# Will this change to a Trainium2 kernel pass its check?

The kernel runs 3 model parts in a row (internvit, dcn, santa) on the 8 cores of one Trainium2 chip. It is written with Tile and Bass and kept as a source tree under src/, which a build step joins into one file. The check builds it, runs it in the instruction-level simulator with the race detector on, and compares the outputs with a reference. The source before the change passes.

## The change

~~~diff
--- a/src/dcn/finish.py
+++ b/src/dcn/finish.py
@@ -22,7 +22,8 @@
     f.dve.wait(out)
     sm = f.dve.tick(nc.vector.bn_stats(d.st3[:, b, :], d.y1[:, b, :]))
     f.act.wait(t)
-    return sm, f.act.tick(nc.scalar.copy(d.y1T[:, :, 64 * b : 64 * b + 64], bank[:, :, 1::2]))
+    tokens = d.y1TB[:] if b == 2 else d.y1TA[:, :, 64 * b : 64 * b + 64]
+    return sm, f.act.tick(nc.scalar.copy(tokens, bank[:, :, 1::2]))
 def run(k, d, m, s):
     nc, pp = k.nc, k.arena.pp
     with k.flows.section("dcn_finish") as f:
@@ -44,12 +45,13 @@
         deep(1, ready)
         token_block(k, f, d, 0, spare[0], out[0])
         _, y = token_block(k, f, d, 1, spare[2], out[1])
+        f.finish(y, d.y1TA)
         ready = normalize(k, f, d, "B")
         deep(2, ready)
         f.pe.wait(y)
         sm, ym = token_block(k, f, d, 2, spare[1], out[2])
         f.finish(sm, d.st3)
-        f.finish(ym, d.y1T, pp[2])
+        f.finish(ym, d.y1TB, pp[2])
         z = deep(3, ready)
         f.finish(out[3], d.y1, pp[0], d.gn, d.bb, k.c.eps5, *(getattr(d, n + h) for n in ("xp", "stall", "mv", "rs") for h in "AB"))
         f.finish(z, d.h2allA, d.h2allB, k.stream.slot("d23"))
--- a/src/dcn/plan.py
+++ b/src/dcn/plan.py
@@ -47,6 +47,7 @@
     "h2A": ([256], BF16, 43008),
     "h2B": ([256], BF16, 43520),
     "y1": ([4, 256], BF16, 40960),
-    "y1T": ([2, 192], BF16, 49152),
+    "y1TA": ([2, 128], BF16, 49152),
+    "y1TB": ([2, 64], BF16, 49664),
 }
 
--- a/src/santa/down.py
+++ b/src/santa/down.py
@@ -24,11 +24,11 @@
             f.finish(f.pe.tick(warm(k, pp[2][:, 0, :], 24)), pp[2], k.c.ones)
         for b, (n, y2) in enumerate(((128, s.y2a), (64, s.y2b))):
             t, o = slice(b * P, b * P + n), pp[i][:n, b, 0:P]
-            shares = [got[:, r, t] for r in range(8)] + [d.y1T[:, i, t]]
+            shares = [got[:, r, t] for r in range(8)] + [(d.y1TA, d.y1TB)[b][:, i, :]]
             z = f.pe.tick(accumulate(k, o, ((x, k.c.ident[:]) for x in shares)))
             f.dve.wait(z)
             m = f.dve.tick(nc.vector.tensor_add(y2[:n, i, :], o, s.bd[:n, i * P : (i + 1) * P]))
             f.finish(m, y2)
         f.finish(m, s.bd, pp[i])
-        f.finish(z, got, d.y1T, k.c.ident)
+        f.finish(z, got, d.y1TA, d.y1TB, k.c.ident)
 
--- a/src/santa/mlp.py
+++ b/src/santa/mlp.py
@@ -14,7 +14,7 @@
         f.sp.wait(hid[-1])
         share(k, f, vm, "B", pp[3], None, None)
         f.finish(norm.last, pp[2], s.mv, s.yall, s.st3all)
-        f.finish(norm.h[15], s.tt, s.rs, k.c.eps5)
+        f.finish(norm.h[15], s.tt, s.rs, s.rsb, k.c.eps5)
         f.finish(hid[-1], pp[0], pp[1], s.hid, k.tail.cols)
         f.end(s.h, k.c.ones, k.c.identf, *(k.stream.slot(f"su{j}") for j in range(4)), lanes=("pe",))
 def run_down(k, s, vm):
--- a/src/santa/plan.py
+++ b/src/santa/plan.py
@@ -13,6 +13,7 @@
     "st3all": ([8, 3, 6], F32, 12288),
     "tt": ([4, 192], F32, 16384),
     "h": ([16, 192], BF16, 19456),
+    "rsb": ([192], F32, 25600),
     "hid": ([8, 192], BF16, 27136),
     "mv": ([3, 2], F32, 30208),
     "rs": ([3], F32, 30240),
--- a/src/santa/up.py
+++ b/src/santa/up.py
@@ -19,9 +19,15 @@
         k, f, s, nc = self.k, self.f, self.s, self.k.nc
         t = s.tt[:, j % 4, :]
         f.dve.wait(self.spread, self.h.get(j - 4))
-        m = f.dve.tick(nc.vector.tensor_tensor(t, s.yall[:, j // 2, j % 2, :], self.rows[:, 0, 0:192], ALU.subtract))
+        m = self.last = f.dve.tick(nc.vector.tensor_tensor(t, s.yall[:, j // 2, j % 2, :], self.rows[:, 0, 0:192], ALU.subtract))
         f.dve.wait(m)
-        m = self.last = f.dve.tick(nc.vector.tensor_tensor(t, t, self.rows[:, 1, 0:192], ALU.mult))
+        if j % 2 and j > 1:
+            f.pool.wait(m, self.rsb)
+            m = f.pool.tick(nc.gpsimd.tensor_tensor(t, t, s.rsb[:], ALU.mult))
+        else:
+            m = self.last = f.dve.tick(nc.vector.tensor_tensor(t, t, self.rows[:, 1, 0:192], ALU.mult))
+        if j == 1:
+            self.rsb = f.dve.tick(nc.vector.tensor_copy(s.rsb[:], self.rows[:, 1, 0:192]))
         f.act.wait(m)
         self.h[j] = f.act.tick(nc.scalar.activation(s.h[:, j, :], t, ACT.Identity, bias=k.tail.col(cfg.N + "b_m", j), scale=k.tail.col(cfg.N + "g_m", j)))
 def up(k, f, s, norm, banks):
--- a/src/schedule.py
+++ b/src/schedule.py
@@ -12,7 +12,7 @@
     v, m, d, s = setup(k)
     pp, tiles = k.arena.pp, arrivals(v, m, d, s)
     att = Attend(k, v, (pp[0], pp[3]), [pp[2][:, i, :] for i in range(2)], [pp[1][:, i, :] for i in range(2)])
-    with k.x.line(len(tiles) + 2, [t[:] for t in tiles]) as line:
+    with k.x.line(len(tiles) + 3, [t[:] for t in tiles]) as line:
         internvit(k, line, v, m, d, s, att)
         dcn(k, line, m, d, s)
         tokens(k, line, m, d, s)
@@ -41,8 +41,9 @@
         line.gather(stall, st, "R p b c -> S p R b c")
         line.gather(h2all, h2, "R p c -> S p R c")
     finish.run(k, d, m, s)
+    line.gather(s.yall[:, :, :, 0:128], d.y1TA, "R p m t -> S p R m t")
     line.gather(s.st3all, d.st3, "R p b c -> S p R b c")
-    line.gather(s.yall, d.y1T, "R p m t -> S p R m t")
+    line.gather(s.yall[:, :, :, 128:192], d.y1TB, "R p m t -> S p R m t")
     for every, half in ((s.every1a, 0), (s.every1b, 1)):
         line.to_first(lambda r: every[:, r], d.y1[:, 2 * half : 2 * half + 2], every)
 def tokens(k, line, m, d, s):
~~~

## Review

The diff splits d.y1T into d.y1TA and d.y1TB, adds s.rsb, and raises the first argument of k.x.line from len(tiles) + 2 to len(tiles) + 3. Where in src/ are y1T, yall, line( and gather( defined and used, and does any reader of y1T remain outside the hunks?

~~~text
$ grep -rnE 'y1T|yall|def line|def gather|\.gather\(|\.line\(|def setup|def arrivals|def to_first|class Line|def finish|def end' src
src/internvit/norm2.py:40:    def finish(self):
src/schedule.py:15:    with k.x.line(len(tiles) + 2, [t[:] for t in tiles]) as line:
src/schedule.py:21:    line.gather(v.mrall, v.mr, "R p c -> S p R c")
src/schedule.py:31:    line.gather(d.yT, m.y0A, "R p k j -> S p R k j")
src/schedule.py:37:        line.gather(x1all, x1h, "R p m c -> S p R m c")
src/schedule.py:41:        line.gather(stall, st, "R p b c -> S p R b c")
src/schedule.py:42:        line.gather(h2all, h2, "R p c -> S p R c")
src/schedule.py:44:    line.gather(s.st3all, d.st3, "R p b c -> S p R b c")
src/schedule.py:45:    line.gather(s.yall, d.y1T, "R p m t -> S p R m t")
src/dcn/plan.py:50:    "y1T": ([2, 192], BF16, 49152),
src/dcn/finish.py:25:    return sm, f.act.tick(nc.scalar.copy(d.y1T[:, :, 64 * b : 64 * b + 64], bank[:, :, 1::2]))
src/dcn/finish.py:52:        f.finish(ym, d.y1T, pp[2])
src/common/flow.py:25:    def finish(self, mark, *tensors):
src/common/flow.py:27:    def end(self, *tensors, lanes=ENGINES):
src/common/exchange.py:5:class Line:
src/common/exchange.py:11:    def gather(self, out, mine, pattern, **wait):
src/common/exchange.py:16:        self.gather(flags, flag, "R p c -> S p R c", block_collective=True)
src/common/exchange.py:27:    def to_first(self, slot, mine, every):
src/common/exchange.py:43:    def line(self, n, outs):
src/setup.py:11:def setup(k):
src/setup.py:29:def arrivals(v, m, d, s):
src/setup.py:30:    return [v.mrall, v.gotA, v.gotB, *(getattr(m, n + h) for n in "hg" for h in "AB"), d.yT, d.flags, d.x1allA, d.d2gotA, d.x1allB, d.d2gotB, d.stallA, d.stallB, d.h2allA, d.h2allB, s.st3all, s.yall, s.every0, s.every1a, s.every1b, s.got0, s.got1, s.every2a, s.every2b]
src/santa/down.py:27:            shares = [got[:, r, t] for r in range(8)] + [d.y1T[:, i, t]]
src/santa/down.py:33:        f.finish(z, got, d.y1T, k.c.ident)
src/santa/mlp.py:16:        f.finish(norm.last, pp[2], s.mv, s.yall, s.st3all)
src/santa/plan.py:10:    "yall": ([8, 2, 192], BF16, 0),
src/santa/up.py:22:        m = f.dve.tick(nc.vector.tensor_tensor(t, s.yall[:, j // 2, j % 2, :], self.rows[:, 0, 0:192], ALU.subtract))
~~~

The grep listed the y1T lines in schedule.py:45, dcn/plan.py:50, dcn/finish.py:25 and 52, and santa/down.py:27 and 33, all inside hunks, and Line and gather sit in src/common/exchange.py. How do Line and k.x.line (line 43) use the count n, the outs list and the semaphores, and does gather depend on a whole-tile out from the outs list?

~~~text
$ cat -n src/common/exchange.py | sed -n '1,75p'
1	from contextlib import contextmanager
2	from concourse import mybir
3	from concourse.replica_groups import get_cc_xor_peer_info, get_hbm_peer
4	from src.common.types import CORES, GROUPS
5	class Line:
6	    def __init__(self, tc, cc):
7	        self.tc, self.cc, self.used = tc, cc, 0
8	    def _sem(self):
9	        self.used += 1
10	        return self.cc.sems[self.used - 1]
11	    def gather(self, out, mine, pattern, **wait):
12	        sem = self._sem()
13	        inc = self.cc.remote_dma_broadcast_einops(out[:], mine[:], remote_sem=sem, repeat=pattern)
14	        self.cc.wait_inc(sem, inc, acquire=[out[:]], **wait)
15	    def meet(self, flags, flag):
16	        self.gather(flags, flag, "R p c -> S p R c", block_collective=True)
17	    def swap(self, out, mine, pattern):
18	        sem = self._sem()
19	        inc = self.cc.remote_dma_broadcast_einops(out[:], mine[:], remote_sem=sem, rearrange=pattern)
20	        self.cc.wait_inc(sem, inc, acquire=[out[:]])
21	    def to_sibling(self, out, mine):
22	        sem = self._sem()
23	        for arm in self.tc.SwitchCoreId([mybir.EngineType.Pool], n=128):
24	            peer = get_hbm_peer(arm.pa)
25	            self.cc.remote_dma(out, mine, remote_sem=sem, pid=peer.peer_pid, routing_id=peer.peer_routing_id, dma_engine_mask=peer.peer_dma_mask)
26	        self.cc.wait_inc(sem, 16, acquire=[out])
27	    def to_first(self, slot, mine, every):
28	        sem = self._sem()
29	        route = lambda core, rank, node: get_cc_xor_peer_info(core, rank, node_id_4=node)
30	        total = sum(bin(route(r, r, 0).peer_dma_mask).count("1") for r in range(1, CORES))
31	        self.tc.nc.sync.dma_start(out=slot(0), in_=mine)
32	        for arm in self.tc.SwitchCoreId([mybir.EngineType.Pool], n=128):
33	            rank = arm.logical % CORES
34	            if rank:
35	                to = route(arm.logical, rank, arm.node_id_4)
36	                self.cc.remote_dma(slot(rank), mine, remote_sem=sem, pid=to.peer_pid, routing_id=to.peer_routing_id, dma_engine_mask=to.peer_dma_mask)
37	            else:
38	                self.cc.wait_inc(sem, total, acquire=[every[:]])
39	class Exchange:
40	    def __init__(self, k):
41	        self.k = k
42	    @contextmanager
43	    def line(self, n, outs):
44	        with self.k.tc.collective(replica_groups=GROUPS, sems=n, shared_outs=outs) as cc:
45	            yield Line(self.k.tc, cc)
~~~

Line.gather takes one semaphore per use, sends with remote_dma_broadcast_einops(out[:], mine[:]) and acquires out[:]; line() passes n and outs to tc.collective. From the schedule.py hunks: what is the order of sends and waits around finish.run, and how many semaphores does the schedule take in all against len(tiles) + 3?

~~~text
$ cat -n src/schedule.py | sed -n '1,75p'
1	from src.common.types import P
2	from src.dcn import cross0, cross1, finish, weights
3	from src.internvit import enter, half_b, ln1
4	from src.internvit import mlp as vmlp
5	from src.internvit.attend import Attend
6	from src.outputs import store
7	from src.santa import config as santa
8	from src.santa import mlp as smlp
9	from src.santa.down import reduce
10	from src.setup import arrivals, setup
11	def run(k):
12	    v, m, d, s = setup(k)
13	    pp, tiles = k.arena.pp, arrivals(v, m, d, s)
14	    att = Attend(k, v, (pp[0], pp[3]), [pp[2][:, i, :] for i in range(2)], [pp[1][:, i, :] for i in range(2)])
15	    with k.x.line(len(tiles) + 2, [t[:] for t in tiles]) as line:
16	        internvit(k, line, v, m, d, s, att)
17	        dcn(k, line, m, d, s)
18	        tokens(k, line, m, d, s)
19	def internvit(k, line, v, m, d, s, att):
20	    ln1.statistics(k, v)
21	    line.gather(v.mrall, v.mr, "R p c -> S p R c")
22	    enter.run(k, v, att)
23	    enter.to_owners(line, v.mixa, v.gotA)
24	    half_b.run(k, v, m, att)
25	    enter.to_owners(line, v.mixb, v.gotB)
26	    line.to_sibling(m.hA[:, 1], m.hA[:, 0])
27	    vmlp.first(k, v, m)
28	    line.to_sibling(m.hB[:, 1], m.hB[:, 0])
29	    line.to_sibling(m.gA[:], m.sA[:])
30	    vmlp.total(k, m, "A")
31	    line.gather(d.yT, m.y0A, "R p k j -> S p R k j")
32	    vmlp.second_up(k, m, lambda f: weights.load_rows(k, f, d, (s.bd, santa.N + "b_down")), lambda f: weights.fold(k, f), d.flag)
33	    line.meet(d.flags, d.flag)
34	def dcn(k, line, m, d, s):
35	    cross0.run(k, d)
36	    for x1all, x1h, d2got, d2p in ((d.x1allA, d.x1hA, d.d2gotA, d.d2pA), (d.x1allB, d.x1hB, d.d2gotB, d.d2pB)):
37	        line.gather(x1all, x1h, "R p m c -> S p R m c")
38	        line.swap(d2got, d2p, "R p s c -> s p R c")
39	    cross1.run(k, d)
40	    for stall, st, h2all, h2 in ((d.stallA, d.stA, d.h2allA, d.h2A), (d.stallB, d.stB, d.h2allB, d.h2B)):
41	        line.gather(stall, st, "R p b c -> S p R b c")
42	        line.gather(h2all, h2, "R p c -> S p R c")
43	    finish.run(k, d, m, s)
44	    line.gather(s.st3all, d.st3, "R p b c -> S p R b c")
45	    line.gather(s.yall, d.y1T, "R p m t -> S p R m t")
46	    for every, half in ((s.every1a, 0), (s.every1b, 1)):
47	        line.to_first(lambda r: every[:, r], d.y1[:, 2 * half : 2 * half + 2], every)
48	def tokens(k, line, m, d, s):
49	    smlp.run_up(k, s, m)
50	    store(k, s, "0a")
51	    store(k, s, "1")
52	    line.to_sibling(m.gB[:], m.sB[:])
53	    vmlp.total(k, m, "B")
54	    smlp.run_down(k, s, m)
55	    line.swap(s.got0, s.part0, "R p s t -> s p R t")
56	    line.to_first(lambda r: s.every0[:, r], m.y0r[:], s.every0)
57	    line.swap(s.got1, s.part1, "R p s t -> s p R t")
58	    store(k, s, "0b")
59	    for i in range(2):
60	        reduce(k, s, d, i)
61	        for every, n, y2 in ((s.every2a, P, s.y2a), (s.every2b, 64, s.y2b)):
62	            line.to_first(lambda r: every[0:n, r, i], y2[0:n, i], every)
63	    store(k, s, "2")
~~~

Lines 43-63 show finish.run, then the st3all send, then yall; the loop over reduce uses every2a and every2b twice, and the y1TA send would now come first. A core could then write a peer's s.yall before its B half is ended, so the question from schedule.py line 12: where does setup place the plans, and which tiles lie under yall?

~~~text
$ cat -n src/setup.py | sed -n '1,45p'
1	from types import SimpleNamespace
2	from src.common import consts
3	from src.common.params import Pack
4	from src.dcn import config as dcn
5	from src.dcn import plan as dplan
6	from src.internvit import config as vit
7	from src.internvit import plan as vplan
8	from src.santa import config as santa
9	from src.santa import plan as splan
10	SLOTS = [*range(19), 0, 1, 9]
11	def setup(k):
12	    sem, ins = k.tc.alloc_semaphore, k.ins
13	    some = lambda name, n: [sem(f"{name}{i}") for i in range(n)]
14	    k.sems = SimpleNamespace(x=some("x", 8), own=some("own", 2), w=some("w", 3), early=sem("early"), late=sem("late"), tail=sem("tail"))
15	    consts.make(k)
16	    k.stream.plan(vit.loads(ins) + dcn.loads(ins) + santa.loads(ins), SLOTS)
17	    place, over = k.arena.place, k.arena.over_slots
18	    v, m, d, s = place("vit", vplan.ENTER), place("mlp", vplan.MLP), place("dcn", dplan.PLACES), place("santa", splan.PLACES)
19	    more = [(d, place("dcn2", dplan.LATER)), (d, over("dcn3", dplan.OVER_UP, 2, 4)), (d, over("dcn4", dplan.OVER_C0, 10))]
20	    more += [(s, over("santa2", splan.OVER_UP, 2, 4)), (s, over("rows0", splan.ROWS_Y0A, 11)), (s, over("rows1", splan.ROWS_Y0B, 6))]
21	    more += [(s, over("rows2", splan.ROWS_Y1A, 7)), (s, over("rows4", splan.ROWS_Y1B, 12)), (s, over("rows3", splan.ROWS_Y2, 10))]
22	    for layer, tensors in more:
23	        vars(layer).update(vars(tensors))
24	    k.early = Pack(k, vit.EARLY, v.pk0, v.cols0, v.cols0b)
25	    k.late = Pack(k, vit.LATE, v.pk1, v.cols1, v.cols1b)
26	    k.tail = Pack(k, dcn.COLUMNS + santa.COLUMNS, d.pk2, d.cols2)
27	    k.pid, k.spid = k.nc.vector.partition_id(), k.nc.sync.partition_id()
28	    return v, m, d, s
29	def arrivals(v, m, d, s):
30	    return [v.mrall, v.gotA, v.gotB, *(getattr(m, n + h) for n in "hg" for h in "AB"), d.yT, d.flags, d.x1allA, d.d2gotA, d.x1allB, d.d2gotB, d.stallA, d.stallB, d.h2allA, d.h2allB, s.st3all, s.yall, s.every0, s.every1a, s.every1b, s.got0, s.got1, s.every2a, s.every2b]
~~~

Lines 44-45 of schedule.py show that the old order sent st3 and then y1T after finish.run. Only the last lines of src/dcn/plan.py are in the diff: at which offsets and sizes do the dcn tiles lie, and which of them overlap bytes 0 to 6144 (yall), 25600 (rsb), or 49152 (y1TA) if the base is the same?

~~~text
$ cat -n src/dcn/plan.py | sed -n '1,60p'
1	from src.common.types import BF16, F32
2	PLACES = {
3	    "yT": ([8, 8, 64], BF16, 0),
4	    "x1hA": ([2, 256], BF16, 49152),
5	    "own": ([8, 2, 64], BF16, 55296),
6	    "x1A": ([2, 256], F32, 57344),
7	    "x1B": ([2, 256], F32, 63488),
8	    "x1hB": ([2, 256], BF16, 65536),
9	    "h1A": ([2, 256], BF16, 66560),
10	    "gn": ([256], BF16, 69632),
11	    "bn": ([256], BF16, 70144),
12	    "bd3": ([256], BF16, 70656),
13	    "bb": ([256], F32, 71168),
14	    "pk2": ([128], BF16, 72192),
15	    "cols2": ([47], F32, 72448),
16	    "stallA": ([8, 2, 6], F32, 76512),
17	    "stallB": ([8, 2, 6], F32, 76896),
18	    "st3": ([3, 6], F32, 77280),
19	    "stA": ([2, 6], F32, 77376),
20	    "stB": ([2, 6], F32, 77440),
21	    "mvA": ([2, 2], F32, 77504),
22	    "mvB": ([2, 2], F32, 77536),
23	    "rsA": ([2], F32, 77568),
24	    "rsB": ([2], F32, 77600),
25	    "bc0": ([2], F32, 77728),
26	    "flag": ([1], F32, 77760),
27	    "flags": ([8, 1], F32, 76256),
28	    "h1B": ([2, 256], BF16, 77824),
29	    "h2allA": ([8, 256], BF16, 79872),
30	    "h2allB": ([8, 256], BF16, 83968),
31	}
32	OVER_UP = {
33	    "x1allA": ([8, 2, 256], BF16, 0),
34	    "x1allB": ([8, 2, 256], BF16, 8192),
35	    "d2gotA": ([8, 256], BF16, 16384),
36	    "d2gotB": ([8, 256], BF16, 20480),
37	    "d2pA": ([8, 256], BF16, 24576),
38	    "d2pB": ([8, 256], BF16, 28672),
39	}
40	OVER_C0 = {
41	    "x2A": ([2, 256], F32, 0),
42	    "x2B": ([2, 256], F32, 2048),
43	    "xpA": ([2, 256], F32, 4096),
44	    "xpB": ([2, 256], F32, 6144),
45	}
46	LATER = {
47	    "h2A": ([256], BF16, 43008),
48	    "h2B": ([256], BF16, 43520),
49	    "y1": ([4, 256], BF16, 40960),
50	    "y1T": ([2, 192], BF16, 49152),
51	}
~~~

Dcn OVER_UP puts x1allA at 0 to 8192 and d2pA at 24576 to 28672, placed with the arguments 2, 4 by setup.py line 19, and line 20 places santa OVER_UP with the same arguments. Does src/santa/plan.py hold yall and rsb in that table, and which santa tiles neighbour rsb at 25600 to 26368?

~~~text
$ cat -n src/santa/plan.py | sed -n '1,60p'
1	from src.common.types import BF16, F32
2	PLACES = {
3	    "part0": ([8, 192], BF16, 51200),
4	    "part1": ([8, 192], BF16, 54272),
5	    "y2a": ([2, 128], BF16, 57344),
6	    "y2b": ([2, 128], BF16, 57856),
7	    "bd": ([256], BF16, 72640),
8	}
9	OVER_UP = {
10	    "yall": ([8, 2, 192], BF16, 0),
11	    "got0": ([8, 192], BF16, 6144),
12	    "got1": ([8, 192], BF16, 9216),
13	    "st3all": ([8, 3, 6], F32, 12288),
14	    "tt": ([4, 192], F32, 16384),
15	    "h": ([16, 192], BF16, 19456),
16	    "hid": ([8, 192], BF16, 27136),
17	    "mv": ([3, 2], F32, 30208),
18	    "rs": ([3], F32, 30240),
19	}
20	ROWS_Y0A = {"y0a": ([4, 1024], BF16, 0)}
21	ROWS_Y0B = {"every0": ([8, 512], BF16, 0)}
22	ROWS_Y1A = {"every1a": ([8, 2, 256], BF16, 0)}
23	ROWS_Y1B = {"every1b": ([8, 2, 256], BF16, 0)}
24	ROWS_Y2 = {"every2a": ([8, 2, 128], BF16, 0), "every2b": ([8, 2, 128], BF16, 4096)}
~~~

The hunks call f.pool.wait, f.pool.tick and f.finish(y, d.y1TA) before the section ends, and src/common/flow.py holds finish and end. Does src/ use the pool lane, x1all and d2p in other places?

~~~text
$ grep -rnE 'f\.pool|ENGINES|def (tick|wait|place|over_slots|over|section|lane)|x1all|"x1|d2p|k\.flows\.section|free|\.release' src
src/main.py:5:ENGINES = (E.PE, E.Activation, E.DVE, E.Pool, E.SP)
src/main.py:22:    with Kernel(tc, ins, outs) as k, tc.manual_schedule(engines=set(ENGINES)):
src/internvit/mlp.py:8:    with k.flows.section("vit_mlp_a") as f:
src/internvit/mlp.py:9:        b = Half(k, f, v, m, "B", pp[3][:, 1, 0:128], f.pool)
src/internvit/mlp.py:38:    with k.flows.section("vit_up_b") as f:
src/internvit/mlp.py:45:        f.pool.wait(up.done[3])
src/internvit/mlp.py:46:        f.finish(f.pool.tick(k.nc.gpsimd.memset(flag[:], 1.0)), flag)
src/internvit/mlp.py:65:    with k.flows.section("vit_total_" + h) as f:
src/internvit/mlp.py:67:        f.finish(f.pool.tick(k.nc.gpsimd.tensor_tensor(y[:], c[:], g[:], ALU.add)), c, g, y)
src/internvit/half_b.py:18:    with k.flows.section("vit_half_b") as f:
src/internvit/half_b.py:29:        f.finish(att.mixfree[1], v.mixb, v.rc, pp[1])
src/internvit/enter.py:9:    with k.flows.section("vit_attention") as f:
src/internvit/enter.py:47:        att.mixfree = [proj.done[1, 1][1], proj.done[0, 1][1]]
src/internvit/enter.py:53:        f.finish(att.mixfree[1], v.mixa, v.rc)
src/internvit/attend.py:9:        self.units, self.free = 0, [None, None]
src/internvit/attend.py:12:        self.row, self.mixfree, self.rcfree = {}, [None, None], None
src/internvit/attend.py:18:        f.pe.wait(self.free[u], *after)
src/internvit/attend.py:23:        self.free[u] = f.dve.tick(nc.vector.tensor_reduce(v.mneg[:, s % 2, qb, 64:65], buf[:], AX.XY, ALU.max, negate=True))
src/internvit/attend.py:32:        f.pe.wait(self.free[u], self.free[1 - u])
src/internvit/attend.py:37:        self.free[u] = self.row[s] = f.dve.tick(nc.vector.tensor_copy(v.qa[64:65, h, half * cfg.HALF : (half + 1) * cfg.HALF], buf[64:65, 0:512]))
src/internvit/attend.py:53:        f.pe.wait(self.exps[n], self.mixfree[s % 2] if kb == 0 else None)
src/internvit/attend.py:71:        self.mixfree[s % 2] = f.dve.tick(nc.vector.tensor_mul(out[a, :], self.mixbanks[s % 2][a, :], v.rc[a, :]))
src/internvit/qkv.py:10:        for lane, blocks in ((f.pool, range(0, 4)), (f.dve, range(4, 8))):
src/internvit/ln1.py:10:    with k.flows.section("vit_statistics") as f:
src/internvit/ln1.py:30:    f.finish(f.pool.tick(nc.gpsimd.memset(v.va[:, 1, :, 0:64], 1.0)), v.va)
src/schedule.py:36:    for x1all, x1h, d2got, d2p in ((d.x1allA, d.x1hA, d.d2gotA, d.d2pA), (d.x1allB, d.x1hB, d.d2gotB, d.d2pB)):
src/schedule.py:37:        line.gather(x1all, x1h, "R p m c -> S p R m c")
src/schedule.py:38:        line.swap(d2got, d2p, "R p s c -> s p R c")
src/dcn/rows.py:4:    banks, free = [pp[1][:, i, :].bitcast(BF16) for i in range(2)], [None, None]
src/dcn/rows.py:6:        f.pe.wait(free[b % 2])
src/dcn/rows.py:13:        free[b % 2] = lane.tick(copy(y0a[:, b, :], banks[b % 2]))
src/dcn/rows.py:14:    for m in free:
src/dcn/cross0.py:13:    def __init__(self, k, f, d, h, free):
src/dcn/cross0.py:14:        self.k, self.f, self.d, self.free, self.i = k, f, d, free, "AB".index(h)
src/dcn/cross0.py:15:        for n in ("x1", "x1h", "h1", "d2p"):
src/dcn/cross0.py:21:        f.pe.wait(self.free[0])
src/dcn/cross0.py:32:        f.pe.wait(self.free[1])
src/dcn/cross0.py:41:        f.pe.wait(self.hidden, *self.free[2:])
src/dcn/cross0.py:51:            self.out.append(lane.tick(copy(self.d2p[:, 2 * g : 2 * g + 2, :], bank)))
src/dcn/cross0.py:53:            f.finish(m, self.d2p)
(83 lines in all)
~~~

The santa table holds h at 19456 to 25600 and hid from 27136, so rsb at 25600 to 26368 meets no santa tile; yall lies over x1allA by equal slots, and f.pool lanes exist in internvit/mlp.py. In src/common/flow.py, what do wait, tick, finish and end do, and can a tick on one lane be met by another lane's increment?

~~~text
$ cat -n src/common/flow.py | sed -n '1,70p'
1	from contextlib import contextmanager
2	ENGINES = ("pe", "act", "dve", "pool", "sp")
3	SETS = 3
4	class Lane:
5	    def __init__(self, eng, sem, section):
6	        self.eng, self.sem, self.section, self.n, self.seen = eng, sem, section, 0, {}
7	    def tick(self, ins):
8	        ins.then_inc(self.sem, 1)
9	        self.n += 1
10	        return (self.sem, self.n, self.section)
11	    def wait(self, *marks):
12	        for mark in marks:
13	            if mark is not None and mark[2] == self.section and self.seen.get(id(mark[0]), 0) < mark[1]:
14	                self.seen[id(mark[0])] = mark[1]
15	                self.eng.wait_ge(mark[0], mark[1])
16	class Flow:
17	    def __init__(self, done, lanes, section):
18	        self.done, self.lanes, self.section, self.loads = done, lanes, section, {}
19	        for name, lane in lanes.items():
20	            setattr(self, name, lane)
21	    def load(self, lane, sem, out, in_):
22	        lane.eng.dma_start(out=out, in_=in_).then_inc(sem, 16)
23	        self.loads[sem] = self.loads.get(sem, 0) + 16
24	        return (sem, self.loads[sem], self.section)
25	    def finish(self, mark, *tensors):
26	        self.done.setdefault(mark[:2], []).extend(t[:] for t in tensors)
27	    def end(self, *tensors, lanes=ENGINES):
28	        for name in lanes:
29	            if self.lanes[name].n:
30	                self.finish((self.lanes[name].sem, self.lanes[name].n), *tensors)
31	class Flows:
32	    def __init__(self, tc):
33	        nc = tc.nc
34	        self.tc, self.count = tc, 0
35	        self.engines = dict(pe=nc.tensor, act=nc.scalar, dve=nc.vector, pool=nc.gpsimd, sp=nc.sync)
36	        self.sems = [{e: tc.alloc_semaphore(f"{e}{i}") for e in ENGINES} for i in range(SETS)]
37	    @contextmanager
38	    def section(self, name):
39	        sems = self.sems[self.count % SETS]
40	        self.count += 1
41	        done = {}
42	        flow = Flow(done, {e: Lane(self.engines[e], sems[e], self.count) for e in ENGINES}, self.count)
43	        with self.tc.tile_critical(name=name, done=done):
44	            yield flow
45	            for lane in flow.lanes.values():
46	                if lane.n:
47	                    done.setdefault((lane.sem, lane.n), [])
48	            for sem, n in flow.loads.items():
49	                done.setdefault((sem, n), [])
~~~

Lane.wait compares a semaphore with a count, tick adds one, and finish files tensors under the semaphore and count, with one semaphore per lane, so lanes in one section do not share a count. From the up.py hunk: in which order does normalising visit j, what are rows, spread and last, and do mlp.py lines 16 and 17 still cover each read of yall, pp[2] and rsb?

~~~text
$ cat -n src/santa/up.py | sed -n '1,60p'
1	from src.santa import config as cfg
2	from src.common.norm import aggregate, inverse_root
3	from src.common.types import ACT, ALU, GELU, P
4	def spread(k, f, s, bank):
5	    nc, c = k.nc, k.c
6	    m = aggregate(k, f, [s.mv[:, b, :] for b in range(3)], [s.st3all[:, :, b, :] for b in range(3)])
7	    r = inverse_root(k, f, s.rs[:], s.mv[:, :, 1], c.eps5, m)
8	    nc.scalar.preload_act_table_set(GELU)
9	    f.pe.wait(m, r)
10	    for i in range(2):
11	        for b in range(3):
12	            col = s.mv[:, b, 0:1] if i == 0 else s.rs[:, b : b + 1]
13	            ins = nc.tensor.matmul(bank[:, i, 64 * b : 64 * b + 64], col.broadcast_to([P, P]), c.identf[:, 1::2], start=b == 0, stop=b == 2, skip_group_check=True)
14	    return f.pe.tick(ins)
15	class Norm:
16	    def __init__(self, k, f, s, spread, rows):
17	        self.k, self.f, self.s, self.spread, self.rows, self.h = k, f, s, spread, rows, {}
18	    def block(self, j):
19	        k, f, s, nc = self.k, self.f, self.s, self.k.nc
20	        t = s.tt[:, j % 4, :]
21	        f.dve.wait(self.spread, self.h.get(j - 4))
22	        m = f.dve.tick(nc.vector.tensor_tensor(t, s.yall[:, j // 2, j % 2, :], self.rows[:, 0, 0:192], ALU.subtract))
23	        f.dve.wait(m)
24	        m = self.last = f.dve.tick(nc.vector.tensor_tensor(t, t, self.rows[:, 1, 0:192], ALU.mult))
25	        f.act.wait(m)
26	        self.h[j] = f.act.tick(nc.scalar.activation(s.h[:, j, :], t, ACT.Identity, bias=k.tail.col(cfg.N + "b_m", j), scale=k.tail.col(cfg.N + "g_m", j)))
27	def up(k, f, s, norm, banks):
28	    nc = k.nc
29	    w = [k.stream.view(f"su{j}") for j in range(4)]
30	    def mul(m, j):
31	        return nc.tensor.matmul(banks[m // 2][:, m % 2, 0:192], w[j // 4][:, j % 4, m * P : (m + 1) * P], s.h[:, j, :], start=j == 0 and m % 2 == 0, stop=j == 15, skip_group_check=True)
32	    for j in range(12):
33	        norm.block(j)
34	        f.pe.wait(norm.h[j])
35	        for m in range(8):
36	            mul(m, j)
37	    for j in range(12, 16):
38	        norm.block(j)
39	    out = []
40	    for bank in range(4):
41	        for m in (2 * bank, 2 * bank + 1):
42	            for j in range(12, 16):
43	                f.pe.wait(norm.h[j])
44	                ins = mul(m, j)
45	        f.act.wait(f.pe.tick(ins))
46	        for m in (2 * bank, 2 * bank + 1):
47	            out.append(f.act.tick(nc.scalar.activation(s.hid[:, m, :], banks[bank][:, m % 2, 0:192], ACT.Gelu_apprx_tanh, bias=k.tail.col(cfg.N + "b_up", m))))
48	    return out
~~~

Block(j) runs j from 0 to 15 in order (lines 32 and 37); DVE is in one stream, so the last subtract follows each other read of rows, and the j == 1 copy comes before j == 3. Left open is yall at 0 to 6144 over x1allA: in src/dcn/cross1.py, which instruction reads x1allA last, and do stA and h2A come after it?

~~~text
$ cat -n src/dcn/cross1.py | sed -n '1,80p'
1	from src.dcn import config as cfg
2	from src.dcn.cross0 import four, product
3	from src.common.norm import statistics
4	from src.common.pe import accumulate, blocks, turn, warm
5	from src.common.types import ACT, ALU, LOG_EXP, P
6	def run(k, d):
7	    nc, pp = k.nc, k.arena.pp
8	    with k.flows.section("dcn_cross1") as f:
9	        nc.scalar.preload_act_table_set(LOG_EXP)
10	        read = None
11	        for i, h in enumerate("AB"):
12	            x1, x2, xp, st, h2, x1all, d2got = (getattr(d, n + h) for n in ("x1", "x2", "xp", "st", "h2", "x1all", "d2got"))
13	            z1 = pp[2][:, i, :].rearrange("p (m q) -> p m q", m=2)
14	            z = product(k, f, z1, k.stream.view("c1"), lambda j: x1all[:, j // 2, j % 2, :], 16)
15	            f.finish(z, x1all)
16	            f.dve.wait(z)
17	            for m in range(2):
18	                t = f.dve.tick(nc.vector.scalar_tensor_tensor(four(x2[:, m, :]), four(z1[:, m, :]), k.tail.col(cfg.N + "b_c1", m), d.own[:, 4 * i : 4 * i + 4, m, :], ALU.add, ALU.mult))
19	            f.dve.wait(t)
20	            read = read or t
21	            xm = f.dve.tick(nc.vector.tensor_add(x2[:], x2[:], x1[:]))
22	            z2, turned = pp[1][:, i, 0:256], pp[0][:, i, :]
23	            s = f.pe.tick(accumulate(k, z2, ((k.c.ident[:], d2got[:, r, :]) for r in range(8))))
24	            f.finish(s, d2got)
25	            f.act.wait(s)
26	            hm = f.act.tick(nc.scalar.activation(h2[:], z2, ACT.Relu, bias=k.tail.col(cfg.N + "b_d2", 0)))
27	            f.finish(hm, h2)
28	            f.pe.wait(xm)
29	            tm = f.pe.tick(turn(k, blocks(turned, 4), [x2[:, m, b * P : (b + 1) * P] for b in range(2) for m in range(2)], exact=True))
30	            sm = statistics(k, f, st, turned, 2, tm)
31	            f.finish(sm, st)
32	            f.act.wait(tm, sm)
33	            pm = f.act.tick(nc.scalar.copy(xp[:].rearrange("p b c -> p (b c)"), turned))
34	            f.finish(pm, xp, x1, x2)
35	        f.pe.wait(read)
36	        f.finish(f.pe.tick(warm(k, pp[2][:, 0, :], 40)), pp[2], k.c.ones)
37	        f.finish(pm, pp[0], d.own, d.cols2)
38	        f.finish(hm, pp[1])
39	        f.finish(xm, pp[2])
40	        f.finish(tm, k.c.identf, k.c.ident)
41	        f.finish(z, k.stream.slot("c1"))
~~~

Cross1 lines 14, 23 and 26 put the x1allA reads ahead of h2A on PE, so a peer's h2A follows its last read under yall. Still open: exchange.py line 14 acquires a slice of s.yall, twice. Where does lib treat shared_outs, acquire and the out of remote_dma_broadcast_einops, and is a part of a shared tile accepted?

~~~text
$ grep -rnE 'shared_outs|shared_out|acquire|def remote_dma_broadcast_einops|def wait_inc' lib/concourse
(library or docs, not printed)
~~~

The grep pointed to remote_dma_broadcast_einops at lib/concourse/bass.py:811 and to acquires of slices in quad_alltoall.py:1009 (columns) and square_exchange.py:607 (landing slots), so partial acquires are in use there; it did not show the treatment of shared_outs in Tile. From the two yall gathers: what does bass.py from line 811 demand of a strided out, and how does it count increments?

~~~text
$ cat -n lib/concourse/bass.py | sed -n '805,884p'
(library or docs, not printed)
~~~

Lines 811-846 of bass.py hand the output on to the base class, so they showed neither a rule against a slice nor how increments are counted. Those two points stay open, as does the unread part of dcn/finish.py, where normalising half A waits. The other hazards looked at close on the printed lines, if equal slot arguments give equal bases. What does the check say of the changed kernel?

## Verdict

1. The change sends token blocks 0 and 1 (y1TA) before st3, sends block 2 (y1TB) after it, and moves the multiply for odd j from 3 on to Pool, through an SBUF copy, rsb.
2. Semaphores: arrivals has 26 tiles; every2a and every2b are each sent to twice, giving 28, and the added gather gives 29 = len(tiles) + 3. Line._sem gives each gather its own semaphore.
3. Memory: y1TA takes 49152 to 49664 and y1TB 49664 to 49920, the old y1T bytes. rsb takes 25600 to 26368, between h (ends 25600) and hid (27136). Under it lies d2pA, sent in the swap before cross1.
4. Early remote write, the weightiest risk: yall (0 to 6144) lies over x1allA (0 to 8192). Formerly the send followed both halves; now it likely needs half A alone. In cross1 the PE product reading x1allA (line 14) precedes the accumulate (line 23) behind h2A, and the turn behind stA. Half B reads x1allB, from 8192. A peer whose half A has arrived has therefore finished reading x1allA.
5. up.py: j ascends; Pool waits for the subtract and rsb, ACT for Pool, DVE for h[j-4]. DVE order puts the last subtract after every other read of rows, and h[15] follows the last read of rsb.
6. Open: the Rust treatment of a sliced yall, and the unread part of finish.py. Library files acquire slices too, so a refusal is unlikely. Likely outcome: passes.

Forecast: passes.

## The check

~~~text
tile_stack_internvit_dcn_santa.py: 36 modules, 1424 lines
Relative error of output 0 in the simulator: 2.823e-03
Relative error of output 1 in the simulator: 4.592e-03
Relative error of output 2 in the simulator: 5.191e-03
1 passed
~~~

## What the pass rests on

The check passed, with relative errors of at most 5.191e-03. The printed result does not say which order kept it safe. Where does lib/concourse/tile.py document wait_inc, shared_outs and the instructions that wait for arrivals?

~~~text
$ grep -rnE 'def wait_inc|shared_outs|acquire=|arriv|handshake|peer.*(free|ready|slot)' lib/concourse/tile.py
(library or docs, not printed)
~~~

The grep pointed to the collective's page and to wait_inc at line 727 of tile.py, and line 980 looks up the tensor name of a broadcast's out among the shared_outs, a test that the yall slices meet. What do lines 727 to 800 say of the accesses that wait for arrivals, which decides whether a missing peer order under yall is caught?

~~~text
$ cat -n lib/concourse/tile.py | sed -n '727,800p'
(library or docs, not printed)
~~~

Lines 727 to 800 of tile.py begin with wait_inc; the page on the collective comes before them. What does that page promise about a peer's buffer: does any library order keep a send from writing a peer's slot while the peer still reads the former tenant?

~~~text
$ cat -n lib/concourse/tile.py | sed -n '608,684p'
(library or docs, not printed)
~~~

Lines 739-742 of tile.py hold back until the arrivals, on this core, whatever later touches the buffers in acquire= (filled by the peers, or here by a reduce= broadcast with local_sem=), and also what it writes to a write block of SBUF that is common to them. Lines 627-630 say that readiness of data is stated with acquire= or acquire_for_writing= and does not follow from the token. They do not settle whether a peer race under yall would be reported. The ACT wait on Pool in up.py is a new cross-engine order that was read in full. Does the kernel fail when ACT waits for the DVE subtract alone?

For odd j from 3 on, block(j) in src/santa/up.py hands the second pass over s.tt[:, j % 4, :] from DVE to Pool, and f.act.wait(m) holds ACT until Pool has multiplied in place, because m is rebound to the Pool mark. If m keeps the mark of the DVE subtract, ACT reads the tile while Pool is reading and writing it, and nothing orders the two. The race detector should then report Pool's write and ACT's read of tt, first likely at j == 3.

~~~diff
--- a/src/santa/up.py
+++ b/src/santa/up.py
@@ -23,7 +23,7 @@
         f.dve.wait(m)
         if j % 2 and j > 1:
             f.pool.wait(m, self.rsb)
-            m = f.pool.tick(nc.gpsimd.tensor_tensor(t, t, s.rsb[:], ALU.mult))
+            f.pool.tick(nc.gpsimd.tensor_tensor(t, t, s.rsb[:], ALU.mult))
         else:
             m = self.last = f.dve.tick(nc.vector.tensor_tensor(t, t, self.rows[:, 1, 0:192], ALU.mult))
         if j == 1:
~~~

Data race: the build likely succeeds, then the simulator stops with a RaceCondition between Pool's tensor_tensor write and ACT's activation read of s.tt in src/santa/up.py, likely at j == 3.

~~~text
tile_stack_internvit_dcn_santa.py: 36 modules, 1424 lines
E   concourse.bass_interp.WorkerRaceCondition: Worker process crashed during simulation: 1 (exit code 1), 2 (exit code 1), 3 (exit code 1), 4 (exit code 1), 5 (exit code 1), 6 (exit code 1), 7 (exit code 1), 8 (exit code 1)
E   Worker 1 raised bass_rust.RaceCondition: Single-core race (core 0)
E   READ(timed_kernel/santa2_tt_238) without proper synchronization with prior op WRITE(timed_kernel/santa2_tt_238) which is Pool instruction #19, but this READ is only synchronized with Pool instructions through #18.
E   Prior Instruction I-3128 :  PL TensorTensor wait:S[collective_9_88]>=16 out=[dt.float32@timed_kernel/santa2_tt_238_set+576:[[768, 128], [1, 192]]] in=[dt.float32@timed_kernel/santa2_tt_238_set+576:[[768, 128], [1, 192]], dt.float32@timed_kernel/santa2_rsb_240_set:[[192, 128], [1, 192]]] op=AluOpType.mult  update:S[pool1]++1 layer=timed_kernel
E   Current Instruction I-3130 : ACT Activation wait:S[dve1]>=35 out=[dt.bfloat16@timed_kernel/santa2_h_239_set+576:[[3072, 128], [1, 192]]] in=[dt.float32@timed_kernel/santa2_tt_238_set+576:[[768, 128], [1, 192]], dt.float32@timed_kernel/dcn_cols2_198_set+26:[[47, 128], [1, 1]], dt.float32@timed_kernel/dcn_cols2_198_set+10:[[47, 128], [1, 1]], 0] func=ActivationFunctionType.Identity  update:S[act1]++1 layer=timed_kernel
E   Prior WRITE AP: PhysicalAccessPattern(ap=[[768, 128], [1, 192]], offset=576, dtype=dt.float32, dynamic_ap_info=None, memref='timed_kernel/santa2_tt_238', memsetref='timed_kernel/santa2_tt_238_set', shape_register=None, bass_ap=None)
E   Current READ AP: PhysicalAccessPattern(ap=[[768, 128], [1, 192]], offset=576, dtype=dt.float32, dynamic_ap_info=None, memref='timed_kernel/santa2_tt_238', memsetref='timed_kernel/santa2_tt_238_set', shape_register=None, bass_ap=None)
E   Shadow view of prior WRITE:1553
E   Shadow view of current READ:1553
E   Prior Instruction Traceback:
E     File "test_sim_stack_internvit_dcn_santa.py", line 1161, in test_tile_stack_internvit_dcn_santa
E       _rtest()
E     File "test_sim_stack_internvit_dcn_santa.py", line 867, in test_tile_stack_internvit_dcn_santa
E       _ret = tile_stack_internvit_dcn_santa_kernel(tc, ins, outs)
E     File "src/main.py:23, in tile_stack_internvit_dcn_santa_kernel
E       schedule__run(k)
E     File "src/schedule.py:18, in schedule__run
E       schedule__tokens(k, line, m, d, s)
E     File "src/schedule.py:50, in schedule__tokens
E       santa_mlp__run_up(k, s, m)
E     File "src/santa/mlp.py:12, in santa_mlp__run_up
E       hid = santa_up__up(k, f, s, norm, [pp[i // 2][:, i % 2, :].rearrange("p (m q) -> p m q", m=2) for i in range(4)])
E     File "src/santa/up.py:39, in santa_up__up
E       norm.block(j)
E     File "src/santa/up.py:26, in block
E       f.pool.tick(nc.gpsimd.tensor_tensor(t, t, s.rsb[:], common_types__ALU.mult))
E   Current Instruction Traceback:
E     File "test_sim_stack_internvit_dcn_santa.py", line 1161, in test_tile_stack_internvit_dcn_santa
E       _rtest()
E     File "test_sim_stack_internvit_dcn_santa.py", line 867, in test_tile_stack_internvit_dcn_santa
E       _ret = tile_stack_internvit_dcn_santa_kernel(tc, ins, outs)
E     File "src/main.py:23, in tile_stack_internvit_dcn_santa_kernel
E       schedule__run(k)
E     File "src/schedule.py:18, in schedule__run
E       schedule__tokens(k, line, m, d, s)
E     File "src/schedule.py:50, in schedule__tokens
E       santa_mlp__run_up(k, s, m)
E     File "src/santa/mlp.py:12, in santa_mlp__run_up
E       hid = santa_up__up(k, f, s, norm, [pp[i // 2][:, i % 2, :].rearrange("p (m q) -> p m q", m=2) for i in range(4)])
E     File "src/santa/up.py:39, in santa_up__up
...
E     File "src/santa/up.py:32, in block
E       self.h[j] = f.act.tick(nc.scalar.activation(s.h[:, j, :], t, common_types__ACT.Identity, bias=k.tail.col(santa_config__N + "b_m", j), scale=k.tail.col(santa_config__N + "g_m", j)))
E   caused by RuntimeError: in instruction I-3130: OpDebugInfo(OpDebugInfoData { op_name: None, tensorizer_id: None, filename: Some("tile_stack_internvit_dcn_santa.py"), lineno: Some(1285), bass_funcname: Some("santa_up__Norm.block"), kernel_name: Some("test_tile_stack_internvit_dcn_santa:timed_kernel"), 
E   (The other workers' errors are in this exception's `raised`, and on stderr.)
1 failed
~~~

## Why

In src/santa/up.py, block(j) lets Pool multiply s.tt in place for odd j from 3 on, and ACT reads the product in order because m is rebound to Pool's mark before f.act.wait(m). The changed kernel passed with that rebinding. Without it, the printed ACT instruction waits for dve1, and worker 1 raised a RaceCondition between Pool's write and ACT's read of tt at offset 576, which is 3 times 192, so slot 3. The runs do not isolate the other parts: the early y1TA send into yall, which lies over x1allA, the extra semaphore, and the place of rsb. In these runs, block(j) held where ACT waited for the mark of the last write to its tt slot, and raced where ACT waited only for the earlier subtract's mark.

Read before the verdict: src/common/exchange.py:1-75, src/schedule.py:1-75, src/setup.py:1-45, src/dcn/plan.py:1-60, src/santa/plan.py:1-60, src/common/flow.py:1-70, src/santa/up.py:1-60, src/dcn/cross1.py:1-80, lib/concourse/bass.py:805-884.
